# Will this change to a Trainium2 kernel pass its check?

The kernel runs 3 model parts in a row (sdxl, openelm, qwen317) on the 8 cores of one Trainium2 chip. It is written with Tile and Bass and kept as a source tree under src/, which a build step joins into one file. The check builds it, runs it in the instruction-level simulator with the race detector on, and compares the outputs with a reference. The source before the change passes.

## The change

~~~diff
--- a/src/sdxl/cross.py
+++ b/src/sdxl/cross.py
@@ -14,7 +14,7 @@
     for i in range(BLOCKS):
         inst = pe.eng.transpose(view[:, i, :], t["ckH"][:, 128 * i:128 * i + 128], t["ident"][:, :])
     n = pe.did(inst)
-    warm(s, 3, "rows")
+    warm(s, 6, "rows")
     return lambda: act.take(pe, n, t["ckT"][:], view)
 class Groups:
     def __init__(self, s):
@@ -71,45 +71,41 @@
         return lane, lane.take(s.pe, s.pe.did(inst), t["cmT"][:, cols, :], mp[:, 0:n, :])
 def attend(s):
     t, pe, act, dve, g = s.k.t, s.pe, s.act, s.dve, Groups(s)
-    q = g.queries(0, act), g.queries(1, dve)
+    own, theirs = t.pair_of("cross", "next"), t.pair_of("cross", "theirs")
+    q = [g.queries(0, act), g.queries(1, dve)]
+    s.ready(pe, pe.n, t["h2Sa"], t["h2Sb"])
     g.scores(0, q[0])
     g.softmax(0)
     g.scores(1, q[1])
     g.softmax(1)
-    sums, theirs = t.pair_of("cross", "next"), t.pair_of("cross", "theirs")
-    warm(s, 3, "cross")
-    q = [g.queries(2, dve)]
-    normed = [g.normalize(0)]
-    q.append(g.queries(3, dve))
+    q += g.queries(2, dve), g.queries(3, dve)
     s.ready(pe, pe.n, t["s_wcq"])
-    g.scores(2, q[0])
-    put = [g.turn(0, normed[0], act)]
-    g.scores(3, q[1])
-    normed.append(g.normalize(1))
-    g.softmax(2)
-    g.softmax(3)
-    put.append(g.turn(1, normed[1], dve))
-    w = lambda i: t["s_wco"][:, i % BLOCKS, :]
-    mix = lambda i: t["cmT"][:, i, :]
-    mixed = g.mix(0, put[0], dve), g.mix(1, put[1], dve)
-    normed += g.normalize(2), g.normalize(3)
-    for each, part, last in zip(mixed, (range(0, 3), range(3, 5)), (False, True)):
-        pe.wait(*each)
-        project(s, sums, mix, w, part, first=False, last=False)
-        if not last:
-            put.append(g.turn(2, normed[2], act))
-            put.append(g.turn(3, normed[3], dve))
+    for i in (2, 3):
+        g.scores(i, q[i])
+        g.softmax(i)
+    pe.wait(act, g.exps[0])
+    warm(s, 2, "cross")
+    normed = {i: g.normalize(i) for i in (0, 2, 3)}
+    put = {2: g.turn(2, normed[2], act), 3: g.turn(3, normed[3], dve)}
+    normed[1] = g.normalize(1)
     mixed = g.mix(2, put[2], act), g.mix(3, put[3], dve)
+    put |= {0: g.turn(0, normed[0], act), 1: g.turn(1, normed[1], dve)}
+    mix, w = (lambda i: t["cmT"][:, i, :]), (lambda i: t["s_wco"][:, i % BLOCKS, :])
     for each in mixed:
         pe.wait(*each)
     counts = project(s, theirs, mix, w, range(BLOCKS, 2 * BLOCKS))
     for b, lane in enumerate((act, dve)):
         out = t[f"coS{b}"]
         s.ready(lane, lane.take(pe, counts[b], out[:], theirs[:, b, 0:320]), out)
+    for i in range(2):
+        pe.wait(*mixed[i])
+    for each in [g.mix(0, put[0], act), g.mix(1, put[1], dve)]:
+        pe.wait(*each)
+    project(s, own, mix, w, range(BLOCKS), first=False, last=False)
 def run(k):
     with section(k, "cross") as s:
         attend(s)
-        s.finished(s.pe, "h2Sa", "h2Sb", "h2Ra", "h2Rb", "ckT", "cqT", "cP", "cPT", "cmT", "cvH", "s_wco", "ident", *k.pair)
+        s.finished(s.pe, "h2Ra", "h2Rb", "ckT", "cqT", "cP", "cPT", "cmT", "cvH", "s_wco", "ident", *k.pair)
         s.seal(s.act, s.dve)
         s.finished(s.act, "stc", "cP", "cPT", "cmT", "cqT", "epsc", *k.pair)
         s.finished(s.dve, "stc", "cP", "cPT", "cmT", "cqT", *k.pair)
--- a/src/sdxl/plan.py
+++ b/src/sdxl/plan.py
@@ -6,8 +6,8 @@
              ("out0", (5, 7, 6), ("product", "spare")), ("out1", (0, 1, 3, 2), ("scores", "turned")), ("idle", (4,), ("mixed",))],
     "rows": [("sums", (0, 1), ()), ("spread", (2, 3, 4, 5), ()), ("vectors", (7,), ()), ("small", (2,), ("spread",)),
              ("turned", (3, 2), ("spread", "small")), ("keys_turned", (7,), ("vectors",)), ("next", (4, 5), ("spread",)), ("spare", (6,), ())],
-    "cross": [("next", (4, 5), ()), ("queries", (6, 7, 6, 7), ()), ("spare", (3,), ()), ("scores", (0, 1, 2, 3), ("spare",)),
-              ("turned", (0, 1, 2, 3), ("scores",)), ("mixed", (6, 7, 6, 7), ("queries",)), ("theirs", (0, 1), ("turned",))],
+    "cross": [("next", (4, 5), ()), ("queries", (6, 7, 6, 7), ()), ("scores", (0, 1, 2, 3), ()), ("spare", (0,), ("scores",)),
+              ("turned", (0, 1, 2, 3), ("scores", "spare")), ("mixed", (6, 7, 6, 7), ("queries",)), ("theirs", (2, 3), ("turned",))],
     "ffn": [("spare", (7,), ()), ("ring", tuple(range(8)), ("spare",))],
     "sum": [("sums", (6, 7), ()), ("spare", (4,), ())],
 }
--- a/src/sdxl/rows.py
+++ b/src/sdxl/rows.py
@@ -46,7 +46,7 @@
         n = add_partial(s, sums)
         def ahead():
             add_partial(s, again, last=False)
-            warm(s, 1, "rows")
+            warm(s, 3, "rows")
         norm(s, sums, n, 0, t["c_xn"], (t["h2Sa"], t["h2Sb"]), ahead=ahead, beside=lambda: cross.turn_keys(s, copied))
         s.finished(s.pe, "opR0", "opR1", "sumF", "xr", "turnX", "rows6", "lanes2", "ident", "pair2", "ckH", "c_xn", "stl", "vstage1", *k.pair)
         s.seal(s.act, s.dve)
~~~

## Review

The change reorders the cross attention and moves PSUM banks. How do the queries, scores, softmax, normalize, turn and mix steps of src/sdxl/cross.py wait and signal in the source before the change?

~~~text
$ cat -n src/sdxl/cross.py | sed -n '1,80p'
1	from src.common.arena import BF16
2	from src.common.exchange import to_sibling
3	from src.common.fold import project
4	from src.common.order import section
5	from src.common.softmax import divide, exponentials, minus_max
6	from src.common.warm import warm
7	from src.sdxl.config import BLOCKS, ROWS_SENT, SCALE
8	GROUPS = ((0, 0, 3), (0, 3, 2), (1, 0, 3), (1, 3, 2))
9	TILES = [kk for piece in (ROWS_SENT[0] + ROWS_SENT[1], ROWS_SENT[2]) for kk in piece]
10	def turn_keys(s, free):
11	    t, pe, act = s.k.t, s.pe, s.act
12	    pe.wait(s.dve, free)
13	    view = t.bank("rows", "keys_turned").bitcast(BF16).rearrange("p (k n) -> p k n", k=8)[:, 0:BLOCKS, :]
14	    for i in range(BLOCKS):
15	        inst = pe.eng.transpose(view[:, i, :], t["ckH"][:, 128 * i:128 * i + 128], t["ident"][:, :])
16	    n = pe.did(inst)
17	    warm(s, 3, "rows")
18	    return lambda: act.take(pe, n, t["ckT"][:], view)
19	class Groups:
20	    def __init__(self, s):
21	        self.s, st = s, s.k.t["stc"]
22	        self.nmax, self.tot, self.inv = st[:, 0:10], st[:, 10:20], st[:, 20:30]
23	        self.scored, self.exps = {}, {}
24	    def blocks(self, g):
25	        side, first, n = GROUPS[g]
26	        return slice(BLOCKS * side + first, BLOCKS * side + first + n)
27	    def rows(self, side, kk):
28	        c, j = kk // 5, kk % 5
29	        return self.s.k.t[("h2S", "h2R")[side] + "ab"[j // 3]][:, c, j % 3, :]
30	    def queries(self, g, lane):
31	        s, t, (side, first, n) = self.s, self.s.k.t, GROUPS[g]
32	        ps = t.bank("cross", "queries", g).rearrange("p (b n) -> p b n", b=8)
33	        for b in range(n):
34	            for kk in TILES:
35	                col = 128 * (first + b)
36	                inst = s.pe.eng.matmul(ps[:, b, :], t["s_wcq"][:, kk, col:col + 128], self.rows(side, kk), start=kk == TILES[0], stop=kk == TILES[-1])
37	        return lane, lane.take(s.pe, s.pe.did(inst), t["cqT"][:, self.blocks(g), :], ps[:, 0:n, :], SCALE)
38	    def scores(self, g, ready):
39	        s, t, (_, first, n) = self.s, self.s.k.t, GROUPS[g]
40	        s.pe.wait(*ready)
41	        ps, at = t.bank("cross", "scores", g).rearrange("p (b n) -> p b n", b=4), self.blocks(g).start
42	        for b in range(n):
43	            for p in range(2):
44	                rows = slice(64 * p, 64 * p + 64)
45	                inst = s.pe.eng.matmul(ps[rows, b, :], t["cqT"][rows, at + b, :], t["ckT"][rows, first + b, :], start=True, stop=True)
46	        self.scored[g] = ps, s.pe.did(inst)
47	    def softmax(self, g):
48	        t, (_, _, n), cols = self.s.k.t, GROUPS[g], self.blocks(g)
49	        ps, m = self.scored[g]
50	        m = minus_max(self.s, m, ps[:, 0:n, :], self.nmax[:, cols])
51	        self.exps[g] = exponentials(self.s, m, [ps[:, b, :] for b in range(n)], [t["cP"][:, b, :] for b in range(cols.start, cols.stop)],
52	                                    self.nmax[:, cols], self.tot[:, cols])
53	    def normalize(self, g):
54	        t, cols = self.s.k.t, self.blocks(g)
55	        return self.s.dve, divide(self.s, self.exps[g], [t["cP"][:, b, :] for b in range(cols.start, cols.stop)], self.tot[:, cols], self.inv[:, cols])
56	    def turn(self, g, ready, lane):
57	        s, t, n, cols = self.s, self.s.k.t, GROUPS[g][2], self.blocks(g)
58	        s.pe.wait(*ready)
59	        pt = t.bank("cross", "turned", g).bitcast(BF16).rearrange("p (b n) -> p b n", b=8)
60	        for b in range(n):
61	            inst = s.pe.eng.transpose(pt[:, b, :], t["cP"][:, cols.start + b, :], t["ident"][:, :])
62	        return lane, lane.take(s.pe, s.pe.did(inst), t["cPT"][:, cols, :], pt[:, 0:n, :])
63	    def mix(self, g, ready, lane):
64	        s, t, (_, first, n), cols = self.s, self.s.k.t, GROUPS[g], self.blocks(g)
65	        s.pe.wait(*ready)
66	        mp = t.bank("cross", "mixed", g).rearrange("p (b n) -> p b n", b=8)
67	        for b in range(n):
68	            for p in range(2):
69	                col = 128 * (first + b) + 64 * p
70	                inst = s.pe.eng.matmul(mp[64 * p:64 * p + 64, b, :], t["cvH"][:, col:col + 64], t["cPT"][:, cols.start + b, 64 * p:64 * p + 64], start=True, stop=True)
71	        return lane, lane.take(s.pe, s.pe.did(inst), t["cmT"][:, cols, :], mp[:, 0:n, :])
72	def attend(s):
73	    t, pe, act, dve, g = s.k.t, s.pe, s.act, s.dve, Groups(s)
74	    q = g.queries(0, act), g.queries(1, dve)
75	    g.scores(0, q[0])
76	    g.softmax(0)
77	    g.scores(1, q[1])
78	    g.softmax(1)
79	    sums, theirs = t.pair_of("cross", "next"), t.pair_of("cross", "theirs")
80	    warm(s, 3, "cross")
~~~

The lines showed scores, turn and mix on PE each waiting on the count it is handed, and turn writes a bank after waiting for normalize. The file list of the source tree is needed, since cross.py imports from order, warm, fold and softmax under src.common. Which files make up src, and where do the helpers lie?

~~~text
$ wc -l src/*
     1 src/NAME
   206 src/build.py
    43 src/common/arena.py
    13 src/common/banks.py
   110 src/common/consts.py
    51 src/common/exchange.py
    60 src/common/fold.py
    18 src/common/kernel.py
    34 src/common/matmul.py
    63 src/common/order.py
    21 src/common/outputs.py
    11 src/common/peers.py
    28 src/common/quarter.py
    27 src/common/setup.py
    16 src/common/softmax.py
    32 src/common/stream.py
     6 src/common/warm.py
    14 src/main.py
    63 src/openelm/attn.py
     6 src/openelm/config.py
    60 src/openelm/ffn.py
    37 src/openelm/hand_over.py
    14 src/openelm/loads.py
    47 src/openelm/plan.py
    64 src/openelm/qkv.py
    19 src/openelm/rows.py
    29 src/openelm/tables.py
     4 src/qwen317/config.py
   105 src/qwen317/ffn.py
    36 src/qwen317/intake.py
    14 src/qwen317/loads.py
    23 src/qwen317/plan.py
    68 src/schedule.py
   124 src/sdxl/attn.py
    10 src/sdxl/config.py
   119 src/sdxl/cross.py
    38 src/sdxl/cross_kv.py
    82 src/sdxl/ffn.py
    53 src/sdxl/ln1.py
    22 src/sdxl/loads.py
    77 src/sdxl/plan.py
    56 src/sdxl/qkv.py
    68 src/sdxl/rows.py
  1992 total
~~~

The file list placed the helpers in src/common. How do ready, finished, seal, take and did in src/common/order.py turn into waits and releases?

~~~text
$ cat -n src/common/order.py | sed -n '1,63p'
1	from contextlib import contextmanager
2	from concourse import mybir
3	class Lane:
4	    def __init__(self, name, eng, sem):
5	        self.name, self.eng, self.sem = name, eng, sem
6	        self.start()
7	    def start(self):
8	        self.n, self.seen = 0, {}
9	    def did(self, inst):
10	        inst.then_inc(self.sem, 1)
11	        self.n += 1
12	        return self.n
13	    def wait(self, lane, n=None):
14	        n = lane.n if n is None else n
15	        if self.seen.get(lane.name, 0) < n:
16	            self.eng.wait_ge(lane.sem, n)
17	            self.seen[lane.name] = n
18	    def copy(self, out, src, scale=None):
19	        if self.name == "act":
20	            return self.did(self.eng.copy(out, src) if scale is None else self.eng.activation(out, src, mybir.ActivationFunctionType.Copy, scale=scale))
21	        if scale is None:
22	            return self.did(self.eng.tensor_copy(out, src))
23	        return self.did(self.eng.tensor_scalar(out=out, in0=src, scalar1=scale, scalar2=None, op0=mybir.AluOpType.mult))
24	    def take(self, pe, n, out, src, scale=None):
25	        self.wait(pe, n)
26	        return self.copy(out, src, scale)
27	class Section:
28	    def __init__(self, k, done):
29	        self.k, self.done, self.last, self.sealed = k, done, [], []
30	        self.pe, self.act, self.dve, self.pool = (k.lanes[n] for n in ("pe", "act", "dve", "pool"))
31	        for lane in k.lanes.values():
32	            lane.start()
33	    def ready(self, lane, n, *tensors):
34	        self.done.setdefault((lane.sem, n), []).extend(t[:] for t in tensors)
35	    def finished(self, lane, *tensors):
36	        self.last.append((lane, [self.k.t[t] if isinstance(t, str) else t for t in tensors]))
37	    def early(self, lane, *parts):
38	        for part in parts:
39	            if lane.name == "act":
40	                lane.did(lane.eng.copy(part, self.k.t["epsc"][0:part.shape[0], 0:1]))
41	            else:
42	                lane.did(lane.eng.memset(part, 0.0))
43	        lane.wait(lane)
44	    def touch(self, bank, *tensors):
45	        for t in tensors:
46	            col = self.k.t[t][:, 0, 0:1]
47	            self.pe.eng.matmul(bank[0:1, 0:1], col, col, start=True, stop=True)
48	    def seal(self, *lanes):
49	        self.sealed += lanes
50	    def close(self):
51	        for lane in self.sealed:
52	            mark = self.k.t["seal_" + lane.name]
53	            lane.did(lane.eng.copy(mark[:], self.k.t["epsc"][0:1, 0:1]) if lane.name == "act" else lane.eng.memset(mark[:], 0.0))
54	            self.finished(lane, mark)
55	        for lane, tensors in self.last:
56	            self.ready(lane, lane.n, *tensors)
57	@contextmanager
58	def section(k, name):
59	    done = {}
60	    with k.tc.tile_critical(name=name, done=done):
61	        s = Section(k, done)
62	        yield s
63	        s.close()
~~~

The file showed ready registering tiles under one lane count, finished under the last count of its lane, and wait skipping counts already seen. How does src/sdxl/plan.py place h2Sa, h2Sb and the tiles that follow them, besides the PSUM banks?

~~~text
$ cat -n src/sdxl/plan.py | sed -n '1,77p'
1	from src.common.arena import F32, BF16
2	BANKS = {
3	    "ln1": [("turned", (0, 1, 2), ()), ("vectors", (7,), ()), ("spare", (6,), ())],
4	    "qkv": [("spare", (6,), ()), ("k", (4, 5), ()), ("v", (7, 0), ()), ("q", (1, 2), ()), ("last", (3,), ()), ("mem", (4, 5), ("k",))],
5	    "attn": [("scores", (0, 1), ()), ("turned", (2, 3), ()), ("mixed", (4, 4, 4), ()), ("spare", (7,), ()), ("product", (6,), ()),
6	             ("out0", (5, 7, 6), ("product", "spare")), ("out1", (0, 1, 3, 2), ("scores", "turned")), ("idle", (4,), ("mixed",))],
7	    "rows": [("sums", (0, 1), ()), ("spread", (2, 3, 4, 5), ()), ("vectors", (7,), ()), ("small", (2,), ("spread",)),
8	             ("turned", (3, 2), ("spread", "small")), ("keys_turned", (7,), ("vectors",)), ("next", (4, 5), ("spread",)), ("spare", (6,), ())],
9	    "cross": [("next", (4, 5), ()), ("queries", (6, 7, 6, 7), ()), ("spare", (3,), ()), ("scores", (0, 1, 2, 3), ("spare",)),
10	              ("turned", (0, 1, 2, 3), ("scores",)), ("mixed", (6, 7, 6, 7), ("queries",)), ("theirs", (0, 1), ("turned",))],
11	    "ffn": [("spare", (7,), ()), ("ring", tuple(range(8)), ("spare",))],
12	    "sum": [("sums", (6, 7), ()), ("spare", (4,), ())],
13	}
14	REGIONS = [
15	    ("s_wq", 0, [128, 10, 320], BF16, "setup", "s_self"),
16	    ("s_wk", 6400, [128, 10, 320], BF16, "setup", "s_self"),
17	    ("s_wv", 12800, [128, 10, 320], BF16, "setup", "s_self"),
18	    ("s_wckv", 19200, [128, 2, 16, 160], BF16, "setup", "s_self"),
19	    ("s_wo", 29440, [128, 3, 1280], BF16, "setup", "s_self"),
20	    ("opS0", 47360, [128, 1280], BF16, "s_self", "s_mix"),
21	    *((f"opS1{c}", 49920 + 1280 * i, [128, 640], BF16, "s_self", "s_mix") for i, c in enumerate("ab")),
22	    ("s_wcq", 60160, [128, 10, 640], BF16, "setup", "s_rows"),
23	    ("s_wco", 72960, [128, 5, 1280], BF16, "setup", "s_rows"),
24	    ("s_wg", 0, [128, 10, 640], BF16, "s_mix", "s_ffn"),
25	    ("s_wu", 12800, [128, 10, 640], BF16, "s_mix", "s_ffn"),
26	    ("s_wdn", 111360, [128, 5, 1280], BF16, "s_mix", "s_ffn"),
27	    ("stl", 132352, [128, 20], F32, "s_rows", "s_rows"),
28	    ("resid", 133376, [128, 640], F32, "s_oproj", "end"),
29	    ("rows6", 166912, [2, 6, 640], BF16, "setup", "s_rows"),
30	    ("row_down", 135936, [2, 640], BF16, "setup", "e_in"),
31	    ("norm4", 161792, [128, 4, 640], BF16, "s_rows", "s_rows"),
32	    ("xg", 199680, [128, 640], F32, "s_rows", "s_rows"),
33	    *((f"opR{m}", 37120 + 2560 * m, [128, 1280], BF16, "s_self", "s_oproj") for m in range(2)),
34	    ("ckR", 141312, [128, 8, 160], BF16, "s_self", "s_rows"),
35	    ("cvR", 143872, [128, 8, 160], BF16, "s_self", "s_rows"),
36	    ("h3Ra", 146432, [128, 8, 192], BF16, "s_ag", "s_ffn"),
37	    ("h3Rb", 149504, [128, 8, 192], BF16, "s_ag", "s_ffn"),
38	    ("h3Rc", 152576, [128, 8, 256], BF16, "s_ag", "s_ffn"),
39	    ("rsRa", 156672, [128, 3840], BF16, "s_rs", "e_in"),
40	    ("rsRb", 164352, [128, 1280], BF16, "s_rs", "e_in"),
41	    ("y0R", 166912, [128, 8, 640], BF16, "s_ffn", "end"),
42	    *((f"x{j}", 156672 + 2560 * j, [128, 1280], BF16, "setup", "s_self") for j in range(2)),
43	    *((f"xn{j}", 161792 + 2560 * j, [128, 1280], BF16, "s_self", "s_self") for j in range(2)),
44	    ("st1", 132608, [128, 64], F32, "s_self", "s_self"),
45	    ("st2", 132864, [128, 30], F32, "s_self", "s_self"),
46	    ("hT", 177152, [128, 10, 256], BF16, "s_self", "s_self"),
47	    *((name, a, [128, 2, 256], BF16, "s_self", "s_self") for name, a in (("qT", 187392), ("kTo", 188928), ("kTr", 190464))),
48	    *((name, a, [64, 256], BF16, "s_self", "s_self") for name, a in (("qT2", 188416), ("kTo2", 189952), ("kTr2", 191488))),
49	    ("vo", 192000, [128, 2, 320], BF16, "s_self", "s_self"),
50	    ("vr", 193280, [128, 2, 320], BF16, "s_self", "s_self"),
51	    ("P", 194560, [128, 4, 512], BF16, "s_self", "s_self"),
52	    ("PT", 198656, [128, 3, 4, 256], BF16, "s_self", "s_self"),
53	    ("mixS", 52480, [128, 3, 256], BF16, "setup", "s_self"),
54	    ("xr", 204800, [128, 640], BF16, "setup", "s_oproj"),
55	    ("mem", 111360, [128, 2048], BF16, "setup", "s_self"),
56	    ("memT", 115456, [128, 16, 128], BF16, "s_self", "s_self"),
57	    ("ckvS", 146432, [128, 320], BF16, "s_self", "s_mix"),
58	    ("ckT", 179712, [128, 5, 128], BF16, "s_rows", "s_rows"),
59	    ("c_xn", 182272, [128, 640], BF16, "s_rows", "s_rows"),
60	    *((f"{n}H", 90880 + 1280 * i, [128, 640], BF16, "s_oproj", "s_rows") for i, n in enumerate(("ck", "cv"))),
61	    *((f"h2{x}a", 85760 + 1280 * i, [128, 2, 3, 64], BF16, "s_rows", "s_rows") for i, x in enumerate("SR")),
62	    *((f"h2{x}b", 86528 + 1280 * i, [128, 2, 2, 64], BF16, "s_rows", "s_rows") for i, x in enumerate("SR")),
63	    *((f"co{x}{b}", 88320 + 640 * (2 * i + b), [128, 320], BF16, "s_rows", "s_rows") for i, x in enumerate("SR") for b in range(2)),
64	    ("cqT", 186112, [128, 10, 64], BF16, "s_rows", "s_rows"),
65	    ("cmT", 187392, [128, 10, 64], BF16, "s_rows", "s_rows"),
66	    ("cP", 194560, [128, 10, 128], BF16, "s_rows", "s_rows"),
67	    ("cPT", 197120, [128, 10, 128], BF16, "s_rows", "s_rows"),
68	    ("stc", 132864, [128, 32], F32, "s_rows", "s_rows"),
69	    ("f_xn", 177152, [128, 640], BF16, "s_rows", "s_rows"),
70	    ("h3Sab", 139776, [128, 2, 3, 64], BF16, "s_rows", "s_ag"),
71	    ("h3Sc", 140544, [128, 2, 2, 64], BF16, "s_rows", "s_ag"),
72	    ("hid", 187392, [128, 5, 512], BF16, "s_ffn", "s_ffn"),
73	    ("gel", 192512, [128, 2, 512], BF16, "s_ffn", "s_ffn"),
74	    *((f"rsS{m}", 194560 + 2560 * m, [128, 1280], BF16, "s_ffn", "s_rs") for m in range(3)),
75	    *((f"rsS3{c}", 202240 + 1280 * i, [128, 640], BF16, "s_ffn", "s_rs") for i, c in enumerate("ab")),
76	    ("y0", 204800, [128, 640], BF16, "e_in", "end"),
77	]
~~~

The plan put h2Sa at 85760, h2Sb at 86528 and the coS and coR tiles from 88320, with h2S alive only in stage s_rows. How does src/schedule.py order the stages, the exchange of rows, cross, the exchange of sums and later loads around that stage?

~~~text
$ cat -n src/schedule.py | sed -n '1,68p'
1	from src.common import consts, setup
2	from src.common.order import section
3	from src.common.stream import Stream
4	from src.openelm import attn as e_attn, ffn as e_ffn, hand_over, loads as e_loads, plan as e_plan, qkv as e_qkv, tables
5	from src.qwen317 import ffn as q_ffn, intake as q_intake, loads as q_loads, plan as q_plan
6	from src.sdxl import attn, cross, cross_kv, ffn, loads as s_loads, plan as s_plan, qkv, rows
7	STEPS = ["setup", "s_self", "s_ckv", "s_mix", "s_oproj", "s_cq", "s_rows", "s_ag", "s_ffn", "s_rs", "e_in", "e_kv", "e_attn", "e_ag", "e_ffn", "e_rs",
8	         "q_in", "q_ag", "q_ffn", "q_rs", "q_sum", "end"]
9	def plan(k):
10	    for table in (consts.REGIONS, s_plan.REGIONS, e_plan.REGIONS, q_plan.REGIONS):
11	        k.t.place_all(table)
12	    for table in (s_plan.BANKS, e_plan.BANKS, q_plan.BANKS):
13	        k.t.plan_banks(table)
14	    return Stream(k, s_loads.loads(k) | e_loads.loads(k) | q_loads.loads(k))
15	def q(what, a, b):
16	    return [f"q_{what}{i}" for i in range(a, b)]
17	def run(k):
18	    stream = plan(k)
19	    with k.tc.manual_schedule():
20	        setup.load_first(k)
21	        stream.go("x", "qkv")
22	        with section(k, "constants") as s:
23	            consts.make(s)
24	        stream.go("ckv", "wo")
25	        setup.load_rows(k)
26	        stream.go("wcq", "wco")
27	        qkv.run(k)
28	        qkv.exchange(k)
29	        with attn.exchange(k) as send_next:
30	            setup.load(k)
31	            attn.run(k)
32	            send_next()
33	            with section(k, "sums") as s:
34	                consts.make_sums(s)
35	        stream.go("gate0", sent=["opS0", "opS1a", "opS1b", "ckvS"])
36	        cross_kv.halves(k)
37	        rows.first(k)
38	        cross.exchange_rows(k)
39	        cross.run(k)
40	        stream.go("gate1", "up0", sent=["h2Sa", "h2Sb"])
41	        cross.exchange_sums(k)
42	        rows.last(k)
43	        ffn.gather(k)
44	        setup.burst(k, "small_tables", k.pool, tables.small_loads(k))
45	        stream.go("up1", "down0", "down1", "e_qkv", "e_wo0", "e_wo1", "e_wo2", sent=["h3Sab"])
46	        ffn.run(k)
47	        ffn.exchange(k)
48	        hand_over.finish(k)
49	        stream.go("e_gate", "e_up", *q("gate", 0, 2), sent=["rsS0", "rsS1", "rsS2", "rsS3a", "rsS3b"])
50	        with e_qkv.exchange(k):
51	            hand_over.run(k)
52	        stream.go("e_down", *q("gate", 2, 4), sent=["e_kvS"])
53	        hand_over.send_out(k)
54	        e_attn.run(k)
55	        e_ffn.gather(k)
56	        stream.go(*q("gate", 4, 8), *q("up", 0, 5), sent=["e_hS"])
57	        hand_over.store_out(k)
58	        with e_ffn.exchange(k):
59	            e_ffn.run(k)
60	        stream.go(*q("up", 5, 8), *q("down", 0, 1), sent=["e_rsS0", "e_rsS1a", "e_rsS1b"])
61	        q_intake.run(k)
62	        q_ffn.gather(k)
63	        q_intake.send_out(k)
64	        stream.go(*q("down", 1, 4), sent=["q_hS"])
65	        q_intake.store_out(k)
66	        q_ffn.run(k)
67	        q_ffn.exchange(k)
68	        q_ffn.finish(k)
~~~

The cross project step depends on start and stop flags across sections. What does project in src/common/fold.py do with first and last, and which counts does it return?

~~~text
$ cat -n src/common/fold.py | sed -n '1,60p'
1	from src.common.arena import BF16
2	from src.common.kernel import Act, Alu
3	from src.common.warm import warm
4	def halves(ap):
5	    return ap.rearrange("p (a n) -> p a n", a=2)
6	def start_from(s, pair, resid, ident, bias):
7	    for b in range(2):
8	        s.pe.eng.matmul(pair[:, b, 0:320], ident[:, :], resid[:, 320 * b:320 * b + 320], start=True, stop=False)
9	    add_row(s, pair, bias)
10	def add_row(s, pair, row, alone=False):
11	    for b in range(2):
12	        inst = s.pe.eng.matmul(pair[:, b, 0:320], s.k.t["lanes2"][:, :], row[:, 320 * b:320 * b + 320], start=alone, stop=alone)
13	    return s.pe.did(inst)
14	def project(s, pair, lhs, w, steps, first=True, last=True):
15	    pe, counts = s.pe, []
16	    for b in range(2):
17	        for i in steps:
18	            for c in range(2):
19	                col = 640 * c + 320 * b
20	                inst = pe.eng.matmul(pair[64 * c:64 * c + 64, b, 0:320], lhs(i), w(i)[:, col:col + 320],
21	                                     start=first and i == steps[0], stop=last and i == steps[-1])
22	        if last:
23	            counts.append(pe.did(inst))
24	    return counts
25	PIECES = ((0, 3), (3, 5))
26	def layer_norm(s, pair, n, gain, bias, xg, xn, st, small, stage, eps, ahead=None, beside=None):
27	    k, pe, act, dve = s.k, s.pe, s.act, s.dve
28	    bn, mom, tot = st[:, 0:12].rearrange("p (a b) -> p a b", b=6), st[:, 12:14], st[:, 14:18]
29	    ahead() if ahead else warm(s, 5, stage)
30	    for b in range(2):
31	        dve.wait(pe, n[b])
32	        m = dve.did(dve.eng.bn_stats(out=bn[:, b, :], in_=pair[:, b, 0:320]))
33	    dve.wait(dve, m)
34	    dve.wait(dve, dve.did(dve.eng.bn_aggr(out=mom, in_=bn)))
35	    m = dve.did(dve.eng.scalar_tensor_tensor(out=mom[:, 1:2], in0=mom[:, 0:1], scalar=mom[:, 0:1], in1=mom[:, 1:2], op0=Alu.mult, op1=Alu.add))
36	    pe.wait(dve, m)
37	    m = pe.did(pe.eng.matmul(small[:, 0:2], k.t["pair2"][:, :], mom, start=True, stop=True))
38	    put = beside() if beside else warm(s, 6, stage)
39	    dve.wait(pe, m)
40	    dve.wait(dve, dve.did(dve.eng.tensor_copy(tot[:, 0:2], small[:, 0:2])))
41	    m = dve.did(dve.eng.scalar_tensor_tensor(out=tot[:, 2:3], in0=tot[:, 0:1], scalar=tot[:, 0:1], in1=tot[:, 1:2], op0=Alu.mult, op1=Alu.subtract))
42	    act.wait(dve, m)
43	    r = tot[:, 3:4]
44	    act.wait(act, act.did(act.eng.activation(r, tot[:, 2:3], Act.Ln, scale=-1.0, bias=k.eps[eps])))
45	    a = act.did(act.eng.activation(r, r, Act.Exp, scale=-0.5))
46	    if put:
47	        put()
48	    dve.wait(dve, dve.did(dve.eng.scalar_tensor_tensor(out=halves(xg[:]), in0=pair[:, :, 0:320], scalar=tot[:, 0:1], in1=halves(gain), op0=Alu.subtract, op1=Alu.mult)))
49	    dve.wait(act, a)
50	    pieces = [slice(128 * a, 128 * b) for a, b in PIECES]
51	    return [dve.did(dve.eng.scalar_tensor_tensor(out=xn[:, c], in0=xg[:, c], scalar=r, in1=bias[:, c], op0=Alu.mult, op1=Alu.add)) for c in pieces]
52	def turn(s, xn, ready, outs, banks):
53	    pe, done = s.pe, []
54	    for (a, b), bank, n, lane, out in zip(PIECES, banks, ready, (s.act, s.dve), outs):
55	        ps = bank.bitcast(BF16)[:, 0:128 * (b - a)].rearrange("p (j n) -> p j n", j=b - a)
56	        pe.wait(*n)
57	        for j in range(a, b):
58	            inst = pe.eng.transpose(ps[:, j - a, :], xn[:, 128 * j:128 * j + 128], s.k.t["ident"][:, :])
59	        done.append(lane.take(pe, pe.did(inst), out, ps.rearrange("p j (c n) -> p j c n", c=2)))
60	    return done
~~~

The schedule ran stream.go with sent h2Sa and h2Sb right after cross.run, then exchange_sums and rows.last; project returned counts with last set and gave no wait itself. What does go in src/common/stream.py do with the tiles named in sent?

~~~text
$ cat -n src/common/stream.py | sed -n '1,32p'
1	RING = 6
2	def tiles(w, p=128):
3	    return w.rearrange("(k p) n -> p k n", p=p)
4	def runs(w, groups, tiles):
5	    return w.rearrange("(g p j) n -> p g j n", g=groups, j=tiles)
6	def in_columns(tensor, part, source, n=2):
7	    width = source.shape[-1] // n
8	    return [(tensor, part[..., width * i:width * i + width], source[..., width * i:width * i + width]) for i in range(n)]
9	def by_row(tensor, part, source):
10	    return [(tensor, part[:, :, j], source[:, :, j]) for j in range(source.shape[2])]
11	class Stream:
12	    def __init__(self, k, loads):
13	        self.k, self.loads, self.i = k, loads, 0
14	        self.sems = [k.tc.alloc_semaphore(f"stream{i}") for i in range(RING)]
15	    def issue(self, done, steps):
16	        sp, counts = self.k.sp, [0] * RING
17	        for step in steps:
18	            for tensor, part, source in self.loads[step]:
19	                r = self.i % RING
20	                if counts[r]:
21	                    sp.wait_ge(self.sems[r], counts[r])
22	                sp.dma_start(out=part, in_=source).then_inc(self.sems[r], 16)
23	                counts[r] += 16
24	                done.setdefault((self.sems[r], counts[r]), []).append(tensor[:])
25	                self.i += 1
26	    def go(self, *steps, sent=()):
27	        k, done = self.k, {}
28	        with k.tc.tile_critical(name="stream_" + steps[0], done=done):
29	            for name in sent:
30	                k.sp.clobber_nop([k.sp.lower_ap(k.t[name][:])])
31	            self.issue(done, steps)
32	            next(iter(done.values())).extend(k.t[name][:] for name in sent)
~~~

The bank pair named next must be continued by rows.last and begun in rows.first. Which waits and which readers does src/sdxl/rows.py place on that pair and on h2Sa and h2Sb?

~~~text
$ cat -n src/sdxl/rows.py | sed -n '1,68p'
1	from src.common.consts import turn_vectors
2	from src.common.fold import add_row, halves, layer_norm, start_from, turn
3	from src.common.order import section
4	from src.common.warm import warm
5	from src.sdxl import cross
6	from src.sdxl.config import EPS
7	def norm(s, sums, n, i, xn, pieces, **shadow):
8	    t = s.k.t
9	    n = layer_norm(s, sums, n, t["norm4"][:, 2 * i, :], t["norm4"][:, 2 * i + 1, :], t["xg"], xn, t["stl"], t.bank("rows", "small"), "rows", EPS, **shadow)
10	    n = turn(s, xn, [(s.dve, m) for m in n], [x[:].rearrange("p c j n -> p j c n") for x in pieces], t.banks("rows", "turned"))
11	    for lane, m, x in zip((s.act, s.dve), n, pieces):
12	        s.ready(lane, m, x)
13	def spread(s):
14	    t, put = s.k.t, []
15	    for i in range(4):
16	        pair, lane = t.pair_of("rows", "spread", i % 2), (s.dve, s.act)[i % 2]
17	        if i == 2:
18	            warm(s, 4, "rows", cut=2)
19	        if i > 1:
20	            s.pe.wait(*put[i - 2])
21	        n = add_row(s, pair, t["rows6"][:, 2 + i, :], alone=True)
22	        put.append((lane, lane.take(s.pe, n, halves(t["norm4"][:, i, :]), pair[:, :, 0:320])))
23	    copied = turn_vectors(s, 1, t.bank("rows", "vectors"))()
24	    warm(s, 2, "rows", cut=2)
25	    s.pe.wait(*put[2])
26	    s.pe.wait(*put[3])
27	    return copied
28	def add_partial(s, pair, last=True):
29	    t, counts = s.k.t, []
30	    for m in range(2):
31	        for b in range(2):
32	            for c in range(2):
33	                col = 640 * c + 320 * b
34	                inst = s.pe.eng.matmul(pair[64 * c:64 * c + 64, b, 0:320], t["sumF"][:, m].rearrange("p h e t -> p (h e t)"), t[f"opR{m}"][:, col:col + 320], start=False, stop=last and m == 1)
35	            if m:
36	                counts.append(s.pe.did(inst))
37	    return counts
38	def first(k):
39	    t = k.t
40	    with section(k, "rows") as s:
41	        sums, again = t.pair_of("rows", "sums"), t.pair_of("rows", "next")
42	        start_from(s, sums, t["xr"], t["turnX"], t["rows6"][:, 0, :])
43	        copied = spread(s)
44	        start_from(s, again, t["xr"], t["turnX"], t["rows6"][:, 0, :])
45	        add_row(s, again, t["rows6"][:, 1, :])
46	        n = add_partial(s, sums)
47	        def ahead():
48	            add_partial(s, again, last=False)
49	            warm(s, 1, "rows")
50	        norm(s, sums, n, 0, t["c_xn"], (t["h2Sa"], t["h2Sb"]), ahead=ahead, beside=lambda: cross.turn_keys(s, copied))
51	        s.finished(s.pe, "opR0", "opR1", "sumF", "xr", "turnX", "rows6", "lanes2", "ident", "pair2", "ckH", "c_xn", "stl", "vstage1", *k.pair)
52	        s.seal(s.act, s.dve)
53	        s.finished(s.act, "stl", "epsc", "norm4", "ckT", *k.pair)
54	        s.finished(s.dve, "norm4", "xg", "vecs1", "stl", "c_xn", *k.pair)
55	def last(k):
56	    t = k.t
57	    with section(k, "rows_end") as s:
58	        sums, counts = t.pair_of("rows", "next"), []
59	        warm(s, 6, "rows")
60	        for b in range(2):
61	            counts.append(s.pe.did(s.pe.eng.matmul(sums[:, b, 0:320], t["ident"][:, :], t[f"coR{b}"][:], start=False, stop=True)))
62	        norm(s, sums, counts, 1, t["f_xn"], (t["h3Sab"], t["h3Sc"]))
63	        s.dve.did(s.dve.eng.tensor_copy(halves(t["resid"][:]), sums[:, :, 0:320]))
64	        warm(s, 6, "rows")
65	        s.finished(s.pe, "coR0", "coR1", "ident", "pair2", "f_xn", "stl", *k.pair[1:])
66	        s.seal(s.act)
67	        s.finished(s.act, "stl", "epsc", k.pair[1])
68	        s.finished(s.dve, "resid", "norm4", "xg", "stl", "f_xn", *k.pair[1:3])
~~~

The new wait on act uses the value stored in exps. What do exponentials, minus_max and divide in src/common/softmax.py return, and which engine waits on which?

~~~text
$ cat -n src/common/softmax.py | sed -n '1,16p'
1	from src.common.kernel import Act, Alu, AX
2	def minus_max(s, n, ps, out):
3	    s.dve.wait(s.pe, n)
4	    return s.dve.did(s.dve.eng.tensor_reduce(out=out, in_=ps, axis=AX.X, op=Alu.max, negate=True))
5	def exponentials(s, n, ps, P, nmax, tot):
6	    s.act.wait(s.dve, n)
7	    for b, (src, out) in enumerate(zip(ps, P)):
8	        n = s.act.did(s.act.eng.activation(out, src, Act.Exp, bias=nmax[:, b:b + 1], accum_out=tot[:, b:b + 1]))
9	    return n
10	def divide(s, n, P, tot, inv):
11	    dve = s.dve
12	    dve.wait(s.act, n)
13	    dve.wait(dve, dve.did(dve.eng.reciprocal(inv, tot)))
14	    for b, out in enumerate(P):
15	        n = dve.did(dve.eng.tensor_scalar(out=out, in0=out, scalar1=inv[:, b:b + 1], scalar2=None, op0=Alu.mult))
16	    return n
~~~

Those lines showed go using clobber_nop on SP over each sent tile before its loads, and divide ordering DVE after ACT. The hazards are the early PE count releasing h2S, spare bank 0 against scores, theirs in banks 2 and 3 against turned, banks 6 and 7 between queries and mixed, and load order. One hazard is new: own project runs with last=False at the end of attend, so no PE increment follows it in cross, and finished lists cmT, s_wco and pair 2 at an earlier value. Which later tiles lie on bytes 72960 to 85760 or 187392 to 188672 in src/openelm/plan.py?

~~~text
$ cat -n src/openelm/plan.py | sed -n '1,47p'
1	from src.common.arena import F32, BF16
2	BANKS = {
3	    "e_intake": [("picked", (0,), ()), ("small", (1,), ()), ("turned", (2,), ()), ("spare", (7,), ())],
4	    "e_qkv": [("products", (4, 5), ()), ("kv_turned", (3,), ()), ("q_turned", (6,), ())],
5	    "e_attn": [("scores", (0, 1, 2), ()), ("turned", (3, 4, 5), ()), ("values", (6,), ()), ("spare", (7,), ()), ("mixed", (6,), ("values",)),
6	               ("sums", (0,), ("scores",)), ("small", (1,), ("scores",)), ("rows_turned", (2,), ("scores",))],
7	    "e_ffn": [("spare", (7,), ()), ("ring", tuple(range(8)), ("spare",))],
8	    "e_sum": [("sums", (0,), ()), ("spare", (4,), ())],
9	}
10	REGIONS = [
11	    ("e_wq", 25600, [128, 12, 768], BF16, "s_ag", "e_in"),
12	    ("e_wkv", 44032, [128, 2, 12, 192], BF16, "s_ag", "e_in"),
13	    ("e_wo", 53248, [128, 6, 1536], BF16, "s_ag", "e_attn"),
14	    ("e_wg", 71680, [128, 12, 448], BF16, "s_ag", "e_ffn"),
15	    ("e_wu", 82432, [128, 12, 448], BF16, "s_rs", "e_ffn"),
16	    ("e_wdn", 93184, [128, 4, 1536], BF16, "s_ag", "e_ffn"),
17	    ("e_tab", 207360, [96, 4, 5, 32], F32, "s_ffn", "e_in"),
18	    ("e_mask", 209920, [128, 256], BF16, "s_ffn", "e_attn"),
19	    ("e_cs", 210688, [96, 2, 32], BF16, "s_ag", "s_ffn"),
20	    ("e_g", 210816, [96, 2, 64], BF16, "s_ag", "s_ffn"),
21	    ("e_iq", 211072, [128, 1], F32, "s_ag", "s_ffn"),
22	    ("e_ik", 206080, [128, 256], BF16, "s_ffn", "s_ffn"),
23	    ("kvR", 139776, [128, 8, 3, 32], BF16, "e_kv", "e_attn"),
24	    *((f"e_hR{c}", 150528 + 2048 * i, [128, 8, 128], BF16, "e_ag", "e_ffn") for i, c in enumerate("abc")),
25	    ("e_rsRa", 156672, [128, 1536], BF16, "e_rs", "q_in"),
26	    ("e_rsRb", 159744, [128, 1536], BF16, "e_rs", "q_in"),
27	    ("y1R", 61440, [128, 8, 384], BF16, "e_ffn", "end"),
28	    ("ste", 132352, [128, 32], F32, "e_in", "q_in"),
29	    ("e_xn", 177152, [128, 384], BF16, "e_in", "e_attn"),
30	    ("e_hT", 178176, [128, 12, 32], BF16, "e_in", "e_in"),
31	    ("e_q5", 179200, [96, 5, 64], F32, "e_in", "e_in"),
32	    ("e_tmp", 180480, [96, 4, 5, 32], F32, "e_in", "e_in"),
33	    ("e_rot", 183040, [96, 6, 64], BF16, "e_in", "e_in"),
34	    ("e_kvS", 183808, [128, 96], BF16, "e_in", "e_kv"),
35	    ("e_qT", 184064, [64, 3, 128], BF16, "e_in", "e_attn"),
36	    ("e_v", 184832, [128, 3, 2, 64], BF16, "e_attn", "e_attn"),
37	    ("e_P", 185600, [128, 3, 256], BF16, "e_attn", "e_attn"),
38	    ("e_sq", 187392, [96, 5, 64], F32, "e_in", "e_in"),
39	    ("e_PT", 187392, [128, 3, 2, 128], BF16, "e_attn", "e_attn"),
40	    ("e_mT", 188928, [128, 6, 32], BF16, "e_attn", "e_attn"),
41	    ("e_hS", 189440, [128, 12, 32], BF16, "e_attn", "e_ag"),
42	    ("e_hid", 190208, [128, 4, 256], BF16, "e_ffn", "e_ffn"),
43	    ("e_sil", 192512, [128, 2, 256], BF16, "e_ffn", "e_ffn"),
44	    ("e_rsS0", 194560, [128, 1536], BF16, "e_ffn", "e_rs"),
45	    *((f"e_rsS1{c}", 197632 + 1536 * i, [128, 768], BF16, "e_ffn", "e_rs") for i, c in enumerate("ab")),
46	    ("y1", 200704, [128, 384], BF16, "q_in", "end"),
47	]
~~~

The plans put e_wg on 71680 and e_wu on 82432, over s_wco and h2S; schedule.py loads e_gate and e_up after ffn.run with rsS0 to rsS3b in sent, while e_sq and hid reuse cmT's bytes. In which order does src/sdxl/ffn.py use PE, hid and the rsS tiles, and what does it release?

~~~text
$ cat -n src/sdxl/ffn.py | sed -n '18,82p'
18	    gates, ups, done, order = {}, {}, {-2: 0, -1: 0}, list(rows)
19	    def product(out, w, i, steps=order):
20	        if steps[0] == order[0]:
21	            out[i] = banks.take()
22	        q, ps = out[i]
23	        n = accumulate(s, ps, lambda kk: w[:, kk, 128 * i:128 * i + 128], lambda kk: rows[kk], steps,
24	                       first=steps[0] == order[0], last=steps[-1] == order[-1])
25	        if n:
26	            out[i] = q, ps, n
27	    ahead = 0
28	    for steps in ROWS_SENT[:-1]:
29	        for i in range(HIDDEN):
30	            product(gates, t["s_wg"], i, steps)
31	            if i < ahead:
32	                product(ups, t["s_wu"], i, steps)
33	    def hidden(i):
34	        done[i] = gated(s, banks, gates[i], ups[i], t["gel"][:, i % 2, :], done[i - 2], t["hid"][:, i, :], Act.Gelu_apprx_tanh,
35	                        vec(s.k, "sdxl_b_gate", i), vec(s.k, "sdxl_b_up", i))
36	    for i in range(HIDDEN):
37	        product(gates, t["s_wg"], i, ROWS_SENT[-1])
38	        if i < ahead:
39	            product(ups, t["s_wu"], i, ROWS_SENT[-1])
40	            hidden(i)
41	    for i in range(ahead, HIDDEN):
42	        product(ups, t["s_wu"], i)
43	        hidden(i)
44	    return {i: (s.dve, done[i]) for i in range(HIDDEN)}
45	def run(k):
46	    t = k.t
47	    with section(k, "sdxl_ffn") as s:
48	        s.act.eng.preload_act_table(Act.Gelu_apprx_tanh)
49	        warm(s, 12, "ffn")
50	        make_orders(s)
51	        tables.make(s)
52	        banks = Banks(s, "ffn")
53	        ready = up(s, banks)
54	        partial_sums(s, banks, lambda i, m: t["hid"][:, i, 128 * m:128 * m + 128], lambda i: t["s_wdn"][:, i, :], range(HIDDEN), ready,
55	                     pieces(t), (s.dve, s.act, s.act))
56	        s.finished(s.pe, "ident", "h3Ra", "h3Rb", "h3Rc", "s_wg", "s_wu", "s_wdn", "hid")
57	        s.finished(s.act, "gel", "vecs1", *k.pair)
58	        s.finished(s.dve, "gel", "hid", "vecs1", *k.pair)
59	def gather(k):
60	    t, flat = k.t, "p j n -> p (j n)"
61	    all_gather(k, [(t[name][:], t["h3Sab"][:, c].rearrange(flat)) for c, name in enumerate(("h3Ra", "h3Rb"))] +
62	                  [(t["h3Rc"][:], t["h3Sc"][:].rearrange("p c j n -> p (c j n)"))], apart=True)
63	def exchange(k):
64	    t = k.t
65	    send_groups(k, pieces_to_owners([(t["rsRa"], [(1280 * m, t[f"rsS{m}"]) for m in range(3)]), (t["rsRb"], [(0, t["rsS3a"]), (640, t["rsS3b"])])]))
66	def finish(s):
67	    t, p = s.k.t, s.k.t.pair_of("sum", "sums")
68	    def add(m, b, name, at):
69	        for c in range(2):
70	            lanes = slice(64 * c + 32 * (m // 2), 64 * c + 32 * (m // 2) + 32)
71	            col = at + 640 * c + 320 * b
72	            inst = s.pe.eng.matmul(p[lanes, b, 0:320], t["sumE"][:, m % 2].rearrange("p e t -> p (e t)"), t[name][:, col:col + 320], start=False, stop=m % 2 == 1)
73	        return inst
74	    start_from(s, p, t["resid"], t["identf"], t["row_down"])
75	    warm(s, 1, "sum")
76	    for b in range(2):
77	        for m in (0, 2, 1):
78	            add(m, b, "rsRa", 1280 * m)
79	    warm(s, 1, "sum")
80	    for b, lane in enumerate((s.act, s.dve)):
81	        cols = slice(320 * b, 320 * b + 320)
82	        lane.take(s.pe, s.pe.did(add(3, b, "rsRb", 0)), t["y0"][:, cols], p[:, b, 0:320])
~~~

The ffn lines fill hid behind PE products. Open are the bytes below 25600 that gate1 and up0 write earlier. The last readers of the former tenants decide whether SP may write there sooner. On which lines of src are these former tenants used and released?

~~~text
$ grep -rnE 's_w(q|k|v|ckv|o)\b|s_w\{|"s_w" ?\+' src
src/sdxl/cross_kv.py:21:            inst = s.pe.eng.matmul(self.ps.rearrange("p (a n) -> p a n", a=2), t["memT"][:, kk, :], t["s_wckv"][:, :, kk, :], start=kk == 0, stop=kk == KT_MEM - 1)
src/sdxl/attn.py:79:                inst = s.pe.eng.matmul(ps[:, 0:width], t["mixS"][:, i, 128 * m:128 * m + 128], t["s_wo"][:, i, a:a + width], start=i == 0, stop=i == 2)
src/sdxl/attn.py:118:        s.finished(s.pe, "qT", "kTo", "kTr", "qT2", "kTo2", "kTr2", "vo", "vr", "P", "PT", "ident", "mixS", "s_wo", "memT", "s_wckv")
src/sdxl/plan.py:15:    ("s_wq", 0, [128, 10, 320], BF16, "setup", "s_self"),
src/sdxl/plan.py:16:    ("s_wk", 6400, [128, 10, 320], BF16, "setup", "s_self"),
src/sdxl/plan.py:17:    ("s_wv", 12800, [128, 10, 320], BF16, "setup", "s_self"),
src/sdxl/plan.py:18:    ("s_wckv", 19200, [128, 2, 16, 160], BF16, "setup", "s_self"),
src/sdxl/plan.py:19:    ("s_wo", 29440, [128, 3, 1280], BF16, "setup", "s_self"),
src/sdxl/loads.py:7:    out["qkv"] = [(t["s_w" + n], t["s_w" + n][:].rearrange("p (g j) n -> p g j n", j=2), runs(ins["sdxl_w_" + n], 5, 2)) for n in "kvq"]
src/sdxl/loads.py:9:    out["ckv"] += [(t["s_wckv"], t["s_wckv"][:, i].rearrange("p (g j) n -> p g j n", j=RUN), runs(ins[n], KT_MEM // RUN, RUN))
src/sdxl/loads.py:11:    wo, dst = ins["sdxl_w_o"], t["s_wo"]
src/sdxl/loads.py:14:        w, dst = tiles(ins["sdxl_w_" + n]), t["s_w" + n]
src/sdxl/loads.py:17:        dst, w = t["s_w" + n[0]], tiles(ins["sdxl_w_" + n])
src/sdxl/qkv.py:19:            project("k", i, 128, HALF, lambda kk: t["s_wk"][:, kk, cols], hT, (act, dve)[i % 2], t["kTo"][:, i, :])
src/sdxl/qkv.py:24:            project("v", j, 128, 64 * HEADS, lambda kk: t["hT"][:, kk, 128 * j:128 * j + 128], lambda kk: t["s_wv"][:, kk, :],
src/sdxl/qkv.py:30:            project("q", i, 128, HALF, lambda kk: t["s_wq"][:, kk, cols], hT, (dve, act)[i % 2], t["qT"][:, i, :], SCALE)
src/sdxl/qkv.py:38:            for a, w in ((0, "s_wk"), (64, "s_wq")):
src/sdxl/qkv.py:48:        s.finished(s.pe, "s_wq", "s_wk", "s_wv", "hT", "xn0", "xn1", "ident", "vstage0", "mem")
src/common/consts.py:44:    for part in (t["s_wo"][64:128, 2, :], t["mixS"][64:128, 2, :]):
src/common/consts.py:47:    s.finished(dve, "identf", "ident", "epsc", "s_wo", "mixS")
~~~

The lines showed that the former PE readers of the bytes of s_wg and s_wu sit in qkv.py and cross_kv.py, ahead of cross on PE, and that attn.py releases s_wckv. The bank, count and order hazards worked through give no conflict. Does the changed kernel pass the check?

## Verdict

1. The change releases h2S after queries 0 and 1, projects the received half first, moves theirs to banks 2 and 3 and spare to bank 0, and lengthens two warm calls.
2. h2S: rows() reads it for side 0, groups 0 and 1, so the count after queries(1) is true. SP may therefore start gate1 and up0 sooner; the former tenants' readers precede cross on PE.
3. Banks: warm on bank 0 waits for exps[0], which follows minus_max 0. Turns 2 and 3 wait for normed, hence for the exponentials. theirs follows mix 2 and 3, which wait for put[2] and put[3]. Banks 6 and 7 are guarded by scores and the loop over mixed. rows_end reuses pair 1 behind the ACT and DVE keys.
4. Order: normalize 0, 2, 3, turn 3, normalize 1, mix 3, turn 1 on DVE follow the order of PE, so no cycle appears.
5. Heaviest risk: own project has last=False, so cmT, s_wco and pair 2 are listed at a PE count reached before it. rows_end continues banks 4 and 5 on PE; hid overwrites cmT behind later PE products; e_wg overwrites s_wco after go waits for rsS, behind ffn on PE. Program order on PE likely covers each.
6. The sum keeps start and stop flags; the kernel likely passes.

Forecast: passes.

## The check

~~~text
tile_stack_sdxl_openelm_qwen317.py: 41 modules, 1824 lines
Relative error of output 0 in the simulator: 4.930e-03
Relative error of output 1 in the simulator: 6.267e-03
Relative error of output 2 in the simulator: 7.393e-03
1 passed
~~~

## What the pass rests on

The check answered the open question: the changed kernel passed, with relative errors 4.930e-03, 6.267e-03 and 7.393e-03. The bank move puts warm on bank 0, which the first exponentials read, and one wait on act stands between them. Does the race detector stop the kernel when the line pe.wait(act, g.exps[0]) of attend is taken out?

The change moves the spare bank of cross from 3 to 0, where scores(0) lies. The wait on exps[0] holds warm behind the ACT activations that read bank 0. Before it, the waits that attend itself gives PE are for the copies of the queries on act and dve; the DVE copies of groups 2 and 3 follow minus_max 0 but no wait on the exponentials. Without the line nothing orders the writes of warm with the reads by ACT, and the race detector should likely report a RaceCondition on PSUM.

~~~diff
--- a/src/sdxl/cross.py
+++ b/src/sdxl/cross.py
@@ -83,7 +83,6 @@
     for i in (2, 3):
         g.scores(i, q[i])
         g.softmax(i)
-    pe.wait(act, g.exps[0])
     warm(s, 2, "cross")
     normed = {i: g.normalize(i) for i in (0, 2, 3)}
     put = {2: g.turn(2, normed[2], act), 3: g.turn(3, normed[3], dve)}
~~~

Data race: the detector likely reports a RaceCondition between a matmul of warm writing bank 0, the first half of pair0, and an Exp activation of group 0 on ACT that reads the scores there.

~~~text
tile_stack_sdxl_openelm_qwen317.py: 41 modules, 1823 lines
E   concourse.bass_interp.WorkerRaceCondition: Worker process crashed during simulation: 1 (exit code 1), 2 (exit code 1), 3 (exit code 1), 4 (exit code 1), 5 (exit code 1), 7 (exit code 1), 8 (exit code 1)
E   Worker 1 raised bass_rust.PsumBankConflict: PSUM bank conflict (core 0): PE WRITE(pair0) and the earlier Activation READ(pair0) both use PSUM bank 0, partitions 0-31, and nothing orders them: the earlier instruction is Activation instruction #49 and engine PE is only synchronized with Activation instructions through #46. Two engines may not access one 2048-byte PSUM bank within the same 32-partition quadrant at the same time, reads included and whether or not their bytes overlap (here partitions 0-127 on Activation and 0-127 on PE): the bank is one single-ported RAM per partition and the hardware does not arbitrate. On trn2 the NEFF runs to completion and NRT reports TRAINIUM_NC_ERROR_TYPE_PSUM_COLLISION (NRT_EXEC_COMPLETED_WITH_ERR, code 1004), a colliding read can return corrupted data and a colliding Activation or DVE write is mostly dropped; measured for every pairing of a PE write, an Activation read or write and a DVE read or write in one block, clean across quadrants and across banks. Order the two with a semaphore wait, or put them on different banks. (neuron-cc's schedul
E   Prior Instruction I-4490 : ACT Activation out=[dt.bfloat16@timed_kernel/cP_176_set+256:[[1280, 128], [1, 128]], dt.float32@timed_kernel/stc_178_set+12:[[32, 128], [1, 1]]] in=[dt.float32@pair0_set+256:[[1024, 128], [1, 128]], dt.float32@timed_kernel/stc_178_set+2:[[32, 128], [1, 1]], 1, 0] func=ActivationFunctionType.Exp  update:S[lane_act]++1 layer=timed_kernel
E   Current Instruction I-4578 :  PE Matmult out=[dt.float32@pair0_set:[[1024, 128], [1, 512]]] in=[dt.bfloat16@timed_kernel/ident_94_set:[[128, 128], [0, 4], [1, 128]], dt.bfloat16@timed_kernel/ident_94_set:[[128, 128], [1, 128]]] start_tensor_calc=True stop_tensor_calc=True tile_size=(128, 128) tile_position=(0, 0)  layer=timed_kernel
E   Prior READ AP: PhysicalAccessPattern(ap=[[1024, 128], [1, 128]], offset=256, dtype=dt.float32, dynamic_ap_info=None, memref='pair0', memsetref='pair0_set', shape_register=None, bass_ap=None)
E   Current WRITE AP: PhysicalAccessPattern(ap=[[1024, 128], [1, 512]], offset=0, dtype=dt.float32, dynamic_ap_info=None, memref='pair0', memsetref='pair0_set', shape_register=None, bass_ap=None)
E   Prior Instruction Traceback:
E     File "test_sim_stack_sdxl_openelm_qwen317.py", line 1161, in test_tile_stack_sdxl_openelm_qwen317
E       _rtest()
E     File "test_sim_stack_sdxl_openelm_qwen317.py", line 867, in test_tile_stack_sdxl_openelm_qwen317
E       _ret = tile_stack_sdxl_openelm_qwen317_kernel(tc, ins, outs)
E     File "src/main.py:14, in tile_stack_sdxl_openelm_qwen317_kernel
E       schedule__run(common_kernel__Kernel(tc, ins, outs, schedule__STEPS))
E     File "src/schedule.py:39, in schedule__run
E       sdxl_cross__run(k)
E     File "src/sdxl/cross.py:106, in sdxl_cross__run
E       sdxl_cross__attend(s)
E     File "src/sdxl/cross.py:78, in sdxl_cross__attend
E       g.softmax(0)
E     File "src/sdxl/cross.py:51, in softmax
E       self.exps[g] = common_softmax__exponentials(self.s, m, [ps[:, b, :] for b in range(n)], [t["cP"][:, b, :] for b in range(cols.start, cols.stop)],
E     File "src/common/softmax.py:8, in common_softmax__exponentials
E       n = s.act.did(s.act.eng.activation(out, src, common_kernel__Act.Exp, bias=nmax[:, b:b + 1], accum_out=tot[:, b:b + 1]))
E   Current Instruction Traceback:
E     File "test_sim_stack_sdxl_openelm_qwen317.py", line 1161, in test_tile_stack_sdxl_openelm_qwen317
E       _rtest()
E     File "test_sim_stack_sdxl_openelm_qwen317.py", line 867, in test_tile_stack_sdxl_openelm_qwen317
E       _ret = tile_stack_sdxl_openelm_qwen317_kernel(tc, ins, outs)
E     File "src/main.py:14, in tile_stack_sdxl_openelm_qwen317_kernel
E       schedule__run(common_kernel__Kernel(tc, ins, outs, schedule__STEPS))
E     File "src/schedule.py:39, in schedule__run
E       sdxl_cross__run(k)
E     File "src/sdxl/cross.py:106, in sdxl_cross__run
E       sdxl_cross__attend(s)
E     File "src/sdxl/cross.py:86, in sdxl_cross__attend
E       common_warm__warm(s, 2, "cross")
E     File "src/common/warm.py:6, in common_warm__warm
E       s.pe.eng.matmul(bank, ident[:, :], moving, start=True, stop=True)
E   (The other workers' errors are in this exception's `raised`, and on stderr.)
1 failed
~~~

## Why

In src/sdxl/plan.py the change moves the spare bank of cross to bank 0, where scores(0) lies, so warm writes a bank that ACT's Exp activations of group 0 read. In src/sdxl/cross.py the line pe.wait(act, g.exps[0]) holds PE behind them. The changed kernel passed; with only that line removed, worker 1 raised PsumBankConflict between such an Exp, ACT instruction 49, and a warm matmul, both in bank 0 of pair0, with PE synchronized with ACT only through 46. The runs do not isolate the early release of h2Sa and h2Sb, the move of theirs, or the own project without a PE increment.

In cross, PE's later writes to a bank that Exp had read held where waits, direct or through DVE, ordered them after the reads, and failed where nothing did.

Read before the verdict: src/sdxl/cross.py:1-80, src/common/order.py:1-63, src/sdxl/plan.py:1-77, src/schedule.py:1-68, src/common/fold.py:1-60, src/common/stream.py:1-32, src/sdxl/rows.py:1-68, src/common/softmax.py:1-16, src/openelm/plan.py:1-47, src/sdxl/ffn.py:18-82.
